# Will this change to a Trainium2 kernel pass its check?

The kernel runs 3 model parts in a row (ditxl, bertb, codegen350) on the 8 cores of one Trainium2 chip. It is written with Tile and Bass and kept as a source tree under src/, which a build step joins into one file. The check builds it, runs it in the instruction-level simulator with the race detector on, and compares the outputs with a reference. The source before the change passes.

## The change

~~~diff
--- a/src/codegen350/mix.py
+++ b/src/codegen350/mix.py
@@ -18,9 +18,9 @@
             same = mask[:].rearrange("p (b h) -> p b h", h=MY_HEADS).unsqueeze(1).broadcast_to([128, BLOCKS, BLOCK_SEQS, MY_HEADS])
             env.nc.vector.tensor_tensor(pm[:, m, :, parity, :, :], w, same, op=MUL)
     turn_blocks(env, "acc", [p4[:, i, :, :, :].rearrange("b r h s -> b (r h s)") for i in range(2 * PAIRS)], 128, put, rows=SEQS)
-def run(env):
+def run(env, role):
     nc, pm = env.nc, env.buf("c_pm")
-    ps = env.bank("acc")[:, 0 : BLOCKS * 16].rearrange("p (n c) -> p n c", c=16)
+    ps = env.bank(role)[:, 0 : BLOCKS * 16].rearrange("p (n c) -> p n c", c=16)
     for m in range(PAIRS):
         for n in range(BLOCKS):
             values = env.buf(f"c_values{n // (BLOCKS // 2)}")[:, n % (BLOCKS // 2), m * 128 : (m + 1) * 128]
--- a/src/common/ffn.py
+++ b/src/common/ffn.py
@@ -30,7 +30,9 @@
         env.pipeline.run(bank, ps, pairs, engine, lambda: copy(view[:, :, m, :], ps.rearrange("p (s t) -> p s t", s=8)), part)
 def total(env, role, parts, n):
     ps = env.bank(role)[:, 0:n]
-    for r in range(8):
+    add(env, ps, parts, range(8))
+    return ps
+def add(env, ps, parts, cores):
+    for r in cores:
         env.nc.tensor.matmul(ps, lhsT=env.buf("ident")[:], rhs=parts[:, r, :], start=r == 0, stop=r == 7)
-    return ps
 
--- a/src/ditxl/ffn.py
+++ b/src/ditxl/ffn.py
@@ -10,8 +10,18 @@
     ffn.down(env, env.buf("d_w_down"), env.buf(f"d_hid{n}"), FFN_K, KT, env.buf(f"d_part{n}")[:], role, rhythm, ms)
 def send(env, n):
     env.exchange.scatter(env.buf(f"in_y{n}")[:], env.buf(f"d_part{n}")[:], "R p S f -> S p R f")
+def by_feature(ps):
+    return ps.rearrange("p (k t) -> p k t", t=OWN)
 def total(env, n, role="row"):
-    return ffn.total(env, role, env.buf(f"in_y{n}"), KT * OWN).rearrange("p (k t) -> p k t", t=OWN)
+    return by_feature(ffn.total(env, role, env.buf(f"in_y{n}"), KT * OWN))
+class Total:
+    def __init__(self, env, n, role):
+        self.env, self.parts, self.ps = env, env.buf(f"in_y{n}"), env.bank(role)[:, 0 : KT * OWN]
+    def first(self):
+        ffn.add(self.env, self.ps, self.parts, range(0, 4))
+    def second(self):
+        ffn.add(self.env, self.ps, self.parts, range(4, 8))
+        return by_feature(self.ps)
 def finish(env, n, ps):
     nc, t = env.nc, env.buf(f"d_t{n}")
     nc.vector.tensor_tensor(t[:], ps, wide(env.buf("d_mod")[:, 5 * KT : 6 * KT]), op=MUL)
--- a/src/ditxl/plan.py
+++ b/src/ditxl/plan.py
@@ -37,7 +37,7 @@
         out += [Buf(f"d_q{h}", (128, TOKENS), BF16, "start", "ffA"), Buf(f"d_k{h}", (128, TOKENS), BF16, "start", "ffA")]
     spans = {
         "A": (("attA", "attA"), ("attA", "oA"), ("oA", "oA"), ("oA", "oA"), ("ffA", "ffA"), ("ffA", "bo")),
-        "B": (("oA", "ffA"), ("ffA", "bx"), ("bx", "bx"), ("bx", "bx"), ("bo", "cx"), ("cout", "cout")),
+        "B": (("oA", "ffA"), ("ffA", "bx"), ("bx", "bx"), ("bx", "bx"), ("bo", "cx"), ("cmix", "cmix")),
     }
     for n, (att, mix, o, norm, ff, y) in spans.items():
         wide = (128, KT, OWN)
@@ -59,7 +59,7 @@
             Buf(f"d_part{n}", (128, 8, KT * OWN), BF16, ff[0], y[0]),
             Buf(f"d_t{n}", wide, F32, y[0], y[0]),
             Buf(f"d_y{n}", wide, BF16, *y),
-            Buf(f"d_rows{n}", (OWN, WIDTH), BF16, *{"A": ("batt", "cx"), "B": ("cout", "cout")}[n]),
+            Buf(f"d_rows{n}", (OWN, WIDTH), BF16, *{"A": ("batt", "cx"), "B": ("cmix", "cout")}[n]),
         ]
     return out
 VECTOR_ROWS = 2 + 2 + 9 + 4 + 1 + 9
--- a/src/schedule.py
+++ b/src/schedule.py
@@ -188,23 +188,26 @@
     c_qkv.spread_queries(env)
     c_qkv.new_score(env)
     c_ffn.up(env, (2,))
+    half_b = ffn.Total(env, "B", "acc")
+    half_b.first()
     env.enter("cscore")
     scores.matmuls(env)
     c_ffn.up(env, (3,))
     env.tables.use(LN_EXP)
     scores.softmax(env)
     down.ffn()
+    sums = half_b.second()
     env.enter("cmix")
     mix.new_value(env)
     mix.turn(env, mix.spread(env))
+    ffn.finish(env, "B", sums)
     c_out.new_share(env, down.halves)
-    mix.run(env)
-    env.enter("cout")
-    c_out.share(env, down.halves)
-    ffn.finish(env, "B", ffn.total(env, "B", "fill"))
+    mix.run(env, "fill")
     out.turn(env, "B", "acc", [env.nc.vector.tensor_copy, env.nc.scalar.copy])
     out.send(env, "B")
     out.store(env, "B", 0)
+    env.enter("cout")
+    c_out.share(env, down.halves)
     c_out.finish(env)
     c_out.store(env)
 
~~~

## Review

The diff moves the FFN total for "B" into bank "acc", split around scores.matmuls and scores.softmax, and moves the calls after it in src/schedule.py. Which phases, banks and calls stand around lines 150 to 215 of src/schedule.py before the change?

~~~text
$ cat -n src/schedule.py | sed -n '150,215p'
150	    cache.turn_keys(env, range(9, 13))
151	    out.turn(env, "A", "fill", [env.nc.vector.tensor_copy, env.nc.scalar.copy])
152	    warm(env, 4)
153	    env.enter("bo")
154	    b_oproj.project(env)
155	    keys = lambda lo, hi: lambda: cache.turn_keys(env, range(lo, hi))
156	    b_oproj.send(env, (keys(13, 15), keys(15, 17)))
157	    ffn.up(env, "B", ms=[0, 1, 2, 3])
158	    cache.turn_keys(env, range(17, 22))
159	    out.send(env, "A")
160	    env.enter("bff")
161	    b_ffn.up(env, [0])
162	    env.stream.gate(env.last_matmul)
163	    out.store(env, "A", 1)
164	    b_ffn.up(env, [1, 2])
165	    b_ffn.down(env)
166	    ffn.up(env, "B", ms=[4])
167	    env.tables.use(LN_EXP)
168	    ffn.down(env, "B", "fill", ms=range(0, 4))
169	    down = lambda *ms: lambda: ffn.down(env, "B", "fill", "AD", ms)
170	    b_ffn.finish(env, (down(4), down(5), down(6)))
171	def codegen(env):
172	    env.enter("cx")
173	    b_out.turn(env)
174	    norm.receive(env)
175	    ffn.down(env, "B", "fill", ms=(7, 8))
176	    ffn.send(env, "B")
177	    b_out.send(env)
178	    cache.turn_keys(env, range(22, 24))
179	    norm.stats(env)
180	    down = c_ffn.Down(env)
181	    norm.run(env, lambda: (warm(env, 4), down.residual()))
182	    env.stream.gate(env.last_matmul)
183	    c_plan.cache_loads(env, "v", "c_values")
184	    b_out.store(env)
185	    env.enter("cqkv")
186	    c_qkv.run(env)
187	    c_ffn.up(env, (0, 1))
188	    c_qkv.spread_queries(env)
189	    c_qkv.new_score(env)
190	    c_ffn.up(env, (2,))
191	    env.enter("cscore")
192	    scores.matmuls(env)
193	    c_ffn.up(env, (3,))
194	    env.tables.use(LN_EXP)
195	    scores.softmax(env)
196	    down.ffn()
197	    env.enter("cmix")
198	    mix.new_value(env)
199	    mix.turn(env, mix.spread(env))
200	    c_out.new_share(env, down.halves)
201	    mix.run(env)
202	    env.enter("cout")
203	    c_out.share(env, down.halves)
204	    ffn.finish(env, "B", ffn.total(env, "B", "fill"))
205	    out.turn(env, "B", "acc", [env.nc.vector.tensor_copy, env.nc.scalar.copy])
206	    out.send(env, "B")
207	    out.store(env, "B", 0)
208	    c_out.finish(env)
209	    c_out.store(env)
~~~

Lines 185 to 209 showed that the old total ran in cout with bank "fill", while scores.matmuls, c_ffn.up, scores.softmax and down.ffn now lie between the two halves of the "acc" total, and mix.turn between the second half and ffn.finish. From the role names "acc" and "fill" in the diff: which lines in src/ take a bank by role, and where is bank defined?

~~~text
$ grep -rnE '"acc"|"fill"|def bank|\.bank\(|ROLES|BANKS' src
src/ditxl/mod.py:5:    ps = env.bank("row")[:, 0:KT]
src/ditxl/mod.py:18:        out = env.bank(role)[0:1, 0:step]
src/ditxl/mod.py:26:    view = env.bank(role)[:, 0 : this.chunks * 8].rearrange("p (c r) -> p c r", r=8)
src/ditxl/ffn.py:5:def up(env, n, role="acc", ms=None, later=None):
src/ditxl/ffn.py:9:def down(env, n, role="acc", rhythm="AD", ms=None):
src/ditxl/qkv.py:12:def features(env, name, half, heads=range(MY_HEADS), rhythm="AD", role="acc"):
src/ditxl/qkv.py:20:def values(env, tiles, rhythm="A", role="fill"):
src/ditxl/qkv.py:23:        ps = env.bank(role)[:, 0:MY_WIDTH]
src/ditxl/ln1.py:34:        turn_blocks(env, "acc", blocks, 128, lambda ps: out.affine(dst, ps, gain[:, KT + k : KT + k + 1], mod[:, k : k + 1]))
src/ditxl/ln1.py:40:        turn_blocks(env, "fill", blocks, 128, lambda ps: env.nc.vector.tensor_copy(out[:, lo:hi, :], ps), rows=2 * OWN)
src/ditxl/oproj.py:18:        att = env.bank(role)[:, 0 : len(ms) * OWN].rearrange("p (k t) -> p k t", t=OWN)
src/schedule.py:15:ROLES = {"acc": [(b, 1) for b in range(4)], "big": [(0, 2), (2, 2)], "pv": [(4, 1)], "row": [(5, 1)], "fill": [(6, 1), (7, 1)], "duo": [(6, 2), (4, 2)], "six": [(b, 1) for b in (0, 1, 2, 3, 6, 7)]}
src/schedule.py:22:        arena = Arena(tc, sbuf, psum, PHASES, bufs, ROLES, SBUF_BYTES)
src/schedule.py:94:    mod.run(env, 2, "fill")
src/schedule.py:97:    oproj.turn_mix(env, "A", "fill")
src/schedule.py:100:    oproj.project(env, "A", "fill", lambda: late_modulation(env))
src/schedule.py:102:    qkv.features(env, "q", 0, [0], "D", "acc")
src/schedule.py:128:    env.vectors.turn("b", "fill")
src/schedule.py:129:    env.vectors.turn("c", "fill")
src/schedule.py:143:    oproj.turn_mix(env, "B", "fill")
src/schedule.py:144:    oproj.project(env, "B", "fill")
src/schedule.py:151:    out.turn(env, "A", "fill", [env.nc.vector.tensor_copy, env.nc.scalar.copy])
src/schedule.py:168:    ffn.down(env, "B", "fill", ms=range(0, 4))
src/schedule.py:169:    down = lambda *ms: lambda: ffn.down(env, "B", "fill", "AD", ms)
src/schedule.py:175:    ffn.down(env, "B", "fill", ms=(7, 8))
src/schedule.py:204:    ffn.finish(env, "B", ffn.total(env, "B", "fill"))
src/schedule.py:205:    out.turn(env, "B", "acc", [env.nc.vector.tensor_copy, env.nc.scalar.copy])
src/common/warm.py:7:def warm(env, n, role="fill"):
src/common/warm.py:8:    ps = env.bank(role)[:, 0:512]
src/common/arena.py:66:    def bank(self, role, dtype=F32):
src/common/transposes.py:4:    ps = env.bank(role, BF16)
src/common/vectors.py:21:        ps = env.bank(role, BF16)[:, 0 : n + n % 2]
src/common/env.py:8:    def bank(self, role, dtype=None):
src/common/env.py:9:        return self.arena.bank(role) if dtype is None else self.arena.bank(role, dtype)
src/common/linear.py:10:        ps = env.bank(role)[0:length, 0:n]
src/common/attention.py:8:        ps = env.bank(role)[:, 0 : chunks * 512].rearrange("p (c n) -> p c n", n=512)
src/common/attention.py:14:    ps = env.bank(role)
src/common/attention.py:25:        ps = env.bank(role).rearrange("p (c n) -> p c n", n=512)
src/common/attention.py:31:    ps = env.bank(role)[:, 0 : Q_TILES * (width + 1)].rearrange("p (i e) -> p i e", e=width + 1)
src/common/ffn.py:5:def up(env, w, h_all, n_k, my_hidden, bias, hid, role="acc", ms=None, later=None):
(62 lines in all)
~~~

Line 15 of src/schedule.py showed "acc" rotating over banks 0 to 3, "big" over pairs of the same banks and "six" over 0, 1, 2, 3, 6, 7; src/common/arena.py:66 defines bank. How does arena.py choose the next bank, and what happens to a tile that still awaits writes when its bank is taken again?

~~~text
$ cat -n src/common/arena.py | sed -n '1,80p'
1	from dataclasses import dataclass
2	from src.common.types import BF16, F32, P
3	ALIGN = 64
4	BANK_BYTES = 2048
5	@dataclass(frozen=True)
6	class Buf:
7	    name: str
8	    shape: tuple
9	    dtype: object
10	    first: str
11	    last: str
12	    @property
13	    def bytes(self):
14	        n = 4 if self.dtype == F32 else 2
15	        for d in self.shape[1:]:
16	            n *= d
17	        return -(-n // ALIGN) * ALIGN
18	def lay_out(bufs, order):
19	    span = {b.name: (order[b.first], order[b.last]) for b in bufs}
20	    assert len(span) == len(bufs), "two buffers of one name"
21	    length = lambda b: span[b.name][1] - span[b.name][0]
22	    keys = [
23	        lambda b: (-b.bytes, b.name),
24	        lambda b: (-length(b), -b.bytes, b.name),
25	        lambda b: (-b.bytes * (1 + length(b)), b.name),
26	        lambda b: (b.bytes < 4096, -length(b), -b.bytes, b.name),
27	        lambda b: (b.bytes < 4096, span[b.name][0], -b.bytes, b.name),
28	    ]
29	    return min((first_fit(sorted(bufs, key=k), span) for k in keys), key=lambda at: max(at[b.name] + b.bytes for b in bufs))
30	def first_fit(bufs, span):
31	    done, at = [], {}
32	    for b in bufs:
33	        lo, hi = span[b.name]
34	        assert lo <= hi, b.name
35	        busy = sorted((at[c.name], at[c.name] + c.bytes) for c in done if span[c.name][0] <= hi and lo <= span[c.name][1])
36	        pos = 0
37	        for start, end in busy:
38	            if pos + b.bytes <= start:
39	                break
40	            pos = max(pos, end)
41	        at[b.name] = pos
42	        done.append(b)
43	    return at
44	class Arena:
45	    def __init__(self, tc, sbuf_pool, psum_pool, stages, bufs, roles, limit):
46	        self.tc, self.sbuf_pool, self.psum_pool = tc, sbuf_pool, psum_pool
47	        self.order = {s: i for i, s in enumerate(stages)}
48	        self.bufs = {b.name: b for b in bufs}
49	        self.at = lay_out(bufs, self.order)
50	        self.top = max(self.at[b.name] + b.bytes for b in bufs)
51	        assert self.top <= limit, f"the SBUF plan needs {self.top} of {limit} bytes"
52	        self.tiles, self.by_tensor, self.stage = {}, {}, stages[0]
53	        self.roles, self.turn = roles, {r: 0 for r in roles}
54	    def enter(self, stage):
55	        self.stage = stage
56	    def __getitem__(self, name):
57	        b = self.bufs[name]
58	        now = self.order[self.stage]
59	        assert self.order[b.first] <= now <= self.order[b.last], f"{name} used in {self.stage}, planned {b.first}..{b.last}"
60	        if name not in self.tiles:
61	            tile = self.tiles[name] = self.sbuf_pool.tile(list(b.shape), b.dtype, name=name, offset=self.at[name])
62	            self.by_tensor[tile.tensor.name] = tile
63	        return self.tiles[name]
64	    def whole(self, ap):
65	        return self.by_tensor[ap.tensor.name]
66	    def bank(self, role, dtype=F32):
67	        banks = self.roles[role]
68	        first, n = banks[self.turn[role] % len(banks)]
69	        self.turn[role] += 1
70	        cols = n * BANK_BYTES // (2 if dtype == BF16 else 4)
71	        return self.psum_pool.tile([P, cols], dtype, name=f"{role}{first}", offset=first * BANK_BYTES)
~~~

Lines 66 to 71 of src/common/arena.py showed each bank call making a fresh tile at a fixed offset, by a per-role counter alone, so other roles' tiles can land on the open "acc" bank. Scores run between the halves, and mix.new_value and mix.turn between the second half and ffn.finish: which lines of src/codegen350 take banks, turns or pipelines?

~~~text
$ grep -rnE 'bank\(|turn_blocks\(|turn\(|role|pipeline|six|big|duo|pv|linear|ffn\.' src/codegen350
src/codegen350/mix.py:12:def turn(env, p4):
src/codegen350/mix.py:20:    turn_blocks(env, "acc", [p4[:, i, :, :, :].rearrange("b r h s -> b (r h s)") for i in range(2 * PAIRS)], 128, put, rows=SEQS)
src/codegen350/mix.py:23:    ps = env.bank("acc")[:, 0 : BLOCKS * 16].rearrange("p (n c) -> p n c", c=16)
src/codegen350/mix.py:40:    turn_blocks(env, "acc", [vp[:].rearrange("b h e -> b (h e)")], 128, copy, rows=SEQS)
src/codegen350/norm.py:29:        turn_blocks(env, "acc", [by_k[:, k, :], by_k[:, k + 1, :]], 128, put)
src/codegen350/ffn.py:2:from src.common.linear import project, tiles
src/codegen350/ffn.py:13:        self.env, self.halves = env, [env.bank(role)[0:SEQS, 0:512] for role in ("pv", "row")]
src/codegen350/cache.py:11:        ps, keys = env.bank("fill", BF16)[:, 0:512], env.buf(f"c_keys{n // HALF_BLOCKS}")
src/codegen350/scores.py:8:    ps = env.bank("acc")[:, 0 : SEQS * 4].rearrange("p (b g) -> p b g", g=4)
src/codegen350/scores.py:18:    ps = env.bank("acc")[0:SEQS, 0:256].rearrange("p (i c) -> p i c", i=2)
src/codegen350/qkv.py:2:from src.common.linear import accumulate
src/codegen350/qkv.py:7:    ps = env.bank("acc")[0:SEQS, 0 : 3 * MY_WIDTH]
src/codegen350/qkv.py:26:    ps = env.bank("acc")[:, 0 : MY_HEADS * SEQS].rearrange("p (h b) -> p h b", b=SEQS)
src/codegen350/out.py:19:        ps = env.bank("acc")[0:OWN, 0:512]
~~~

The grep showed "acc" taken at scores.py:8 and :18, mix.py:20, :23 and :40, norm.py:29, qkv.py:7 and :26, out.py:19, while down.ffn holds "pv" and "row" (ffn.py:13). Following scores.py:8 and :18: how many "acc" tiles does scores take between first and second, and who reads them?

~~~text
$ cat -n src/codegen350/scores.py | sed -n '1,60p'
1	from src.codegen350.config import HEAD, MY_HEADS, PAIRS, SCALE, SEQS
2	from src.common.ordering import side_by_side
3	from src.common.tables import LN_EXP
4	from src.common.types import ACT, ADD, MAX, SUB, X_AXIS, XY_AXIS
5	NEW, TOP, SHIFT, P_NEW, TOTAL, RECIP, W_NEW = range(7)
6	def matmuls(env):
7	    nc, s1 = env.nc, env.buf("c_s1")
8	    ps = env.bank("acc")[:, 0 : SEQS * 4].rearrange("p (b g) -> p b g", g=4)
9	    for b in range(SEQS):
10	        nc.tensor.matmul(ps[:, b, :], lhsT=env.buf("c_keysT")[:, b, :], rhs=env.buf("c_qb")[:, b, :, :].rearrange("p h i -> p (h i)"), start=True, stop=True)
11	    halves = []
12	    for h, copy in ((0, nc.vector.tensor_copy), (1, nc.scalar.copy)):
13	        rows = slice(h * HEAD, (h + 1) * HEAD)
14	        halves.append(copy(s1[rows, :, :], ps[rows, :, 2 * h : 2 * h + 2].rearrange("p b i -> p i b")))
15	    side_by_side(env, *halves)
16	def softmax(env):
17	    nc, s1, new, p = env.nc, env.buf("c_s1"), env.buf("c_new"), env.buf("c_p")
18	    ps = env.bank("acc")[0:SEQS, 0:256].rearrange("p (i c) -> p i c", i=2)
19	    for parity in range(2):
20	        nc.tensor.transpose(ps[:, parity, :], s1[:, parity, :], env.buf("ident32")[:])
21	    by_head = ps.rearrange("p i (h c) -> p h i c", h=MY_HEADS)
22	    nc.vector.reduce_max(new[:, TOP, :], by_head, axis=XY_AXIS)
23	    nc.vector.tensor_tensor(new[:, TOP, :], new[:, TOP, :], new[:, NEW, :], op=MAX)
24	    nc.vector.tensor_scalar_mul(new[:, SHIFT, :], new[:, TOP, :], -SCALE)
25	    env.tables.use(LN_EXP)
26	    for h in range(MY_HEADS):
27	        out = p[:, :, h, :].rearrange("b (i m) s -> b i m s", i=2)
28	        scores = by_head[:, h, :, :].rearrange("b i (m s) -> b i m s", m=PAIRS)
29	        nc.scalar.activation(out, scores, ACT.Exp, bias=new[:, SHIFT, h : h + 1], scale=SCALE, accum_out=new[:, TOTAL, h : h + 1])
30	    nc.vector.tensor_tensor(new[:, P_NEW, :], new[:, NEW, :], new[:, TOP, :], op=SUB)
31	    nc.scalar.activation(new[:, P_NEW, :], new[:, P_NEW, :], ACT.Exp, scale=SCALE)
32	    nc.vector.tensor_tensor(new[:, TOTAL, :], new[:, TOTAL, :], new[:, P_NEW, :], op=ADD)
33	    nc.vector.reciprocal(new[:, RECIP, :], new[:, TOTAL, :])
~~~

scores.py took one "acc" tile at line 8 and one at line 18. Between them stands c_ffn.up(env, (3,)) from line 193 of src/schedule.py, and codegen350/ffn.py:13 showed the "pv" and "row" halves. What does codegen350/ffn.py pass to its up-projection, and which tiles does down.ffn use?

~~~text
$ cat -n src/codegen350/ffn.py | sed -n '1,45p'
1	from src.codegen350.config import KT, MY_HIDDEN, SEQS, SKIP
2	from src.common.linear import project, tiles
3	from src.common.tables import GELU
4	from src.common.types import ACT
5	def up(env, ms):
6	    nc, h, hid, ks = env.nc, env.buf("c_h"), env.buf("c_hid"), [(k, 128) for k in range(KT)]
7	    evac = lambda m, ps: nc.scalar.activation(hid[:, m, :], ps, ACT.Gelu_apprx_tanh, bias=env.vectors.col("c_b_up", m))
8	    for m in ms:
9	        env.tables.use(GELU)
10	        project(env, "fill", env.buf("c_w_up"), lambda k, rows: h[:, k, SKIP:], [tiles(MY_HIDDEN)[m]], ks, SEQS, lambda i, ps: evac(m, ps))
11	class Down:
12	    def __init__(self, env):
13	        self.env, self.halves = env, [env.bank(role)[0:SEQS, 0:512] for role in ("pv", "row")]
14	    def residual(self):
15	        env, nc = self.env, self.env.nc
16	        for c, ps in enumerate(self.halves):
17	            cols = slice(c * 512, (c + 1) * 512)
18	            nc.tensor.matmul(ps, lhsT=env.buf("eighths")[0:1, 0:SEQS], rhs=env.buf("c_b_down")[0:1, cols], start=True, stop=False)
19	            nc.tensor.matmul(ps, lhsT=env.buf("ident")[:, SKIP:], rhs=env.buf("c_x8")[:, cols], start=False, stop=False)
20	    def ffn(self):
21	        for c, ps in enumerate(self.halves):
22	            for k in range(4):
23	                rhs = self.env.buf("c_w_down")[:, k, c * 512 : (c + 1) * 512]
24	                self.env.nc.tensor.matmul(ps, lhsT=self.env.buf("c_hid")[:, k, :], rhs=rhs, start=False, stop=False)
~~~

The grep also listed mix.py:20 and :40 as "acc" takers, which the changed schedule runs after half_b.second() and before ffn.finish reads sums. How many "acc" tiles do mix.new_value and mix.turn take, and what reads or writes them?

~~~text
$ cat -n src/codegen350/mix.py | sed -n '1,45p'
1	from src.codegen350.config import BLOCKS, BLOCK_SEQS, HEAD, MY_HEADS, PAIRS, SEQS
2	from src.codegen350.scores import P_NEW, RECIP, W_NEW
3	from src.common.ordering import side_by_side
4	from src.common.transposes import turn_blocks
5	from src.common.types import MUL
6	def spread(env):
7	    nc, new, p, p4 = env.nc, env.buf("c_new"), env.buf("c_p"), env.buf("c_p4")
8	    for h in range(MY_HEADS):
9	        copies = p[:, :, h, :].unsqueeze(2).broadcast_to([SEQS, 2 * PAIRS, 4, 16])
10	        nc.vector.tensor_scalar_mul(p4[:, :, :, h, :], copies, new[:, RECIP, h : h + 1])
11	    return p4
12	def turn(env, p4):
13	    pm, mask = env.buf("c_pm"), env.buf("mask")
14	    def put(ps):
15	        for i in [parity * PAIRS + m for m in range(PAIRS) for parity in range(2)]:
16	            parity, m = divmod(i, PAIRS)
17	            w = ps[:, i, :].rearrange("p (n b) -> p n b", b=BLOCK_SEQS).unsqueeze(3).broadcast_to([128, BLOCKS, BLOCK_SEQS, MY_HEADS])
18	            same = mask[:].rearrange("p (b h) -> p b h", h=MY_HEADS).unsqueeze(1).broadcast_to([128, BLOCKS, BLOCK_SEQS, MY_HEADS])
19	            env.nc.vector.tensor_tensor(pm[:, m, :, parity, :, :], w, same, op=MUL)
20	    turn_blocks(env, "acc", [p4[:, i, :, :, :].rearrange("b r h s -> b (r h s)") for i in range(2 * PAIRS)], 128, put, rows=SEQS)
21	def run(env):
22	    nc, pm = env.nc, env.buf("c_pm")
23	    ps = env.bank("acc")[:, 0 : BLOCKS * 16].rearrange("p (n c) -> p n c", c=16)
24	    for m in range(PAIRS):
25	        for n in range(BLOCKS):
26	            values = env.buf(f"c_values{n // (BLOCKS // 2)}")[:, n % (BLOCKS // 2), m * 128 : (m + 1) * 128]
27	            rhs = pm[:, m, n, :, :, :].rearrange("p i b h -> p (i b h)")
28	            nc.tensor.matmul(ps[:, n, :], lhsT=values, rhs=rhs, start=m + n == 0, stop=m == PAIRS - 1, skip_group_check=True)
29	    mixT, halves = env.buf("c_mixT"), []
30	    for parity, copy in ((0, nc.vector.tensor_copy), (1, nc.scalar.copy)):
31	        rows = slice(parity * HEAD, (parity + 1) * HEAD)
32	        src = ps[rows, :, parity * 8 : (parity + 1) * 8].rearrange("p n (b h) -> p h n b", h=MY_HEADS)
33	        halves.append(copy(mixT[rows, :, :].rearrange("p h (n b) -> p h n b", b=BLOCK_SEQS), src))
34	    side_by_side(env, *halves)
35	def new_value(env):
36	    nc, new, vp = env.nc, env.buf("c_new"), env.buf("c_vp")
37	    nc.vector.tensor_tensor(new[:, W_NEW, :], new[:, P_NEW, :], new[:, RECIP, :], op=MUL)
38	    nc.vector.tensor_tensor(vp[:], env.buf("c_val")[:], new[:, W_NEW, :].unsqueeze(2).broadcast_to([SEQS, MY_HEADS, HEAD]), op=MUL)
39	    copy = lambda ps: nc.scalar.copy(env.buf("c_vpT")[:], ps[:, 0, :])
40	    turn_blocks(env, "acc", [vp[:].rearrange("b h e -> b (h e)")], 128, copy, rows=SEQS)
~~~

codegen350/ffn.py:10 showed c_ffn.up on "fill", so "acc" is taken by half_b, scores.py:8 and :18, mix.py:40, then mix.py:20, with sums still unread. If each takes one bank, the fifth is half_b's. From turn_blocks at mix.py:20 and :40: where is it defined, and how many banks does it take?

~~~text
$ grep -rnE . src/common/transposes.py
1:from src.common.types import BF16, P
2:def turn_blocks(env, role, ins, width, copy, rows=P):
3:    nc, ident = env.nc, env.buf("ident")
4:    ps = env.bank(role, BF16)
5:    view = ps[0:width, 0 : len(ins) * rows].rearrange("p (n r) -> p n r", r=rows)
6:    for i, block in enumerate(ins):
7:        env.last_matmul = nc.tensor.transpose(view[:, i, :], block, ident[0:rows, 0:rows])
8:    copy(view)
~~~

From the psum_pool.tile call with an explicit offset at src/common/arena.py:71: which lines in lib/concourse say what a new tile at an occupied offset does to the older tile, whether it waits for release, is ordered by overlap, or is refused?

~~~text
$ grep -rnE 'overlap|release|offset: int|stale|deadlock' lib/concourse/tile.py
(library or docs, not printed)
~~~

transposes.py:4 takes one bank per turn_blocks, so mix.py:20 reaches half_b's bank before ffn.finish reads sums. lib/concourse/tile.py:88 to 93 (slots never seeded) and 2720 to 2735 (free banks and bytes) do not state the rule. What do the docs say of a tile placed over another at an offset and used later?

~~~text
$ grep -rnE 'offset=|same (bytes|slot|offset|address)|after (its|the) (slot|release|tile)|released|reuse' docs
(library or docs, not printed)
~~~

The docs grep pointed to docs/trainium-docs/programming-models/02-tile.md lines 48 to 65, where a tile at an offset gets a wait before its first write and a deadlock stop is mentioned. Does that wait cover users of the earlier tile that come later in program order, such as ffn.finish reading sums after mix.turn?

~~~text
$ cat -n docs/trainium-docs/programming-models/02-tile.md | sed -n '46,66p'
(library or docs, not printed)
~~~

Line 48 showed that a tile's first write waits for the last use of earlier-written tiles on its bytes; it does not separately state later-traced uses. Does src/ fix the engine order with manual_schedule, named in docs/SKILL.md:167, and which phases hold in_yB, d_mod and ident?

~~~text
$ grep -rnE 'manual_schedule|in_y|"d_mod"|Buf\("ident"|^PHASES|TileContext|psum_pool\(' src
src/main.py:10:def tile_stack_ditxl_bertb_codegen350_kernel(tc: tile.TileContext, ins: dict, outs: list) -> None:
src/ditxl/plan.py:11:        Buf("d_mod", (128, 6 * KT), F32, "qkv", "cout"),
src/ditxl/mod.py:25:    nc, rows, mod, this = env.nc, env.buf(f"in_mod{part}"), env.buf("d_mod"), MOD_PARTS[part]
src/ditxl/mod.py:34:    gain, mod = env.buf("d_gain"), env.buf("d_mod")
src/ditxl/mod.py:37:    nc, gain, mod = env.nc, env.buf("d_gain"), env.buf("d_mod")
src/ditxl/ffn.py:12:    env.exchange.scatter(env.buf(f"in_y{n}")[:], env.buf(f"d_part{n}")[:], "R p S f -> S p R f")
src/ditxl/ffn.py:14:    return ffn.total(env, role, env.buf(f"in_y{n}"), KT * OWN).rearrange("p (k t) -> p k t", t=OWN)
src/ditxl/ffn.py:17:    nc.vector.tensor_tensor(t[:], ps, wide(env.buf("d_mod")[:, 5 * KT : 6 * KT]), op=MUL)
src/ditxl/ln1.py:29:    xn, h, mod, gain = env.buf("d_xn"), env.buf("d_h"), env.buf("d_mod"), env.buf("d_gain")
src/ditxl/oproj.py:14:    nc, mod, mixT, w = env.nc, env.buf("d_mod"), env.buf(f"d_mixT{n}"), env.buf("d_w_o")
src/ditxl/oproj.py:28:    nc, mod, gain = env.nc, env.buf("d_mod"), env.buf("d_gain")
src/schedule.py:14:PHASES = ["start", "mod", "qkv", "attA", "oA", "ffA", "bx", "batt", "bo", "bff", "cx", "cqkv", "cscore", "cmix", "cout", "end"]
src/schedule.py:21:    with tc.sbuf_pool(name="arena", bufs=1) as sbuf, tc.psum_pool(name="banks", bufs=1) as psum:
src/schedule.py:27:        with Exchange(env, landing, inboxes.PUSHES) as env.exchange, tc.manual_schedule(engines={PE_QUEUE, ACT_QUEUE, DVE_QUEUE}):
src/common/constants.py:7:        Buf("ident", (P, P), BF16, first, last),
src/inboxes.py:13:            Buf(f"in_y{n}", (128, 8, ditxl.KT * ditxl.OWN), BF16, "start", last),
src/bertb/ffn.py:11:    env.exchange.scatter(env.buf("in_yA")[:, :, 0 : KT * OWN], part[:], "R p S f -> S p R f")
src/bertb/ffn.py:13:    parts = env.buf("in_yA")[:, :, 0 : KT * OWN]
~~~

src/schedule.py:27 showed manual_schedule on PE_QUEUE, ACT_QUEUE and DVE_QUEUE; inboxes.py:13 starts in_yB at "start", its last phase unshown; d_mod reaches cout; ident's bounds stayed unshown. The fifth "acc" tile, at mix.py:20, falls on the bank of sums before ffn.finish. One question left for the check is whether that stops the build.

## Verdict

1. The change sums FFN "B" in an "acc" bank: first half before scores.matmuls, second after down.ffn, and ffn.finish reads it after mix.new_value and mix.turn. Before, schedule.py:204 summed in "fill" and finish followed at once.
2. schedule.py:15 gives "acc" banks 0 to 3, and arena.py:66-71 rotates by a counter without regard to live tiles. With half_b on bank k, scores.py:8 takes k+1, scores.py:18 k+2, mix.py:40 k+3 and mix.py:20 k+4 (mod 4), which is k. c_ffn.up takes "fill" (codegen350/ffn.py:10); the down halves were taken earlier (line 13).
3. 02-tile.md:48 makes the first write of the new tile wait for the last use of the older one. That use is ffn.finish, a vector instruction on ps (ditxl/ffn.py:17), traced after mix.turn.
4. The put of mix.turn is also on vector (mix.py:19) and needs the transposes. schedule.py:27 has manual_schedule for DVE_QUEUE and PE_QUEUE, so likely finish cannot pass put. Transposes wait for finish, finish stands behind put, put waits for the transposes: a cycle. This weighs most.
5. Accumulation on bank k is not interrupted: second comes before k+4.
6. Open: SBUF placement of d_tB, d_yB and d_rowsB in cmix, the last phase of in_yB, and the order of the moved sends; likely secondary to the cycle.

Forecast: deadlock.

## The check

~~~text
tile_stack_ditxl_bertb_codegen350.py: 46 modules, 1544 lines
E   concourse.bass_interp.DeadlockException: Deadlock detected!
E   Tile acc0_3679 (needed by I-3680, InstMatmult from src/common/transposes.py:7) is waiting for a slot of tag 'offset=0 bytes=2048 bufs=1 align_bytes=32' of pool 'banks' (bufs=1); all of that tag's slots are held by acc0_3527.
E   If the tiles on a line above must be live at the same time, raise bufs= for their tag or give some of them another tag.
E   If tiles on the same bytes must be live at the same time, give one of them other bytes, for example with offset= or a larger ring window.
Core 0 deadlocked waiting for tile slot acc0_3679 (space=PSUM, bytes=262144, tag=Some("offset=0 bytes=2048 bufs=1 align_bytes=32_banks_98")) in I-3680
(cores stuck: [0]; every core's waits and its program are in check.log)
1 failed
~~~

## Finding the cause

The check stopped the build at acc0_3679, needed by a matmul of transposes.py:7, with the slot held by acc0_3527. To tie both tiles to lines: what does check.log print on these two tiles and on the instructions around them?

~~~text
$ grep -rnE 'acc0_3679|acc0_3527|I-3680|deadlock|wait.*for' check.log
3:Core 0, ins I-3681, InstMatmult from src/common/transposes.py:7 deadlocked waiting for instruction I-3680, InstMatmult from src/common/transposes.py:7 to start in instruction I-3681
4:Core 0, ins I-3682, InstMatmult from src/common/transposes.py:7 deadlocked waiting for instruction I-3681, InstMatmult from src/common/transposes.py:7 to start in instruction I-3682
5:Core 0, ins I-3682, InstMatmult from src/common/transposes.py:7 deadlocked waiting for instruction I-3680, InstMatmult from src/common/transposes.py:7 to start in instruction I-3682
6:Core 0, ins I-3683, InstMatmult from src/common/transposes.py:7 deadlocked waiting for instruction I-3682, InstMatmult from src/common/transposes.py:7 to start in instruction I-3683
7:Core 0, ins I-3683, InstMatmult from src/common/transposes.py:7 deadlocked waiting for instruction I-3680, InstMatmult from src/common/transposes.py:7 to start in instruction I-3683
8:Core 0, ins I-3683, InstMatmult from src/common/transposes.py:7 deadlocked waiting for instruction I-3681, InstMatmult from src/common/transposes.py:7 to start in instruction I-3683
9:Core 0, ins I-3684, InstMatmult from src/common/transposes.py:7 deadlocked waiting for instruction I-3680, InstMatmult from src/common/transposes.py:7 to start in instruction I-3684
10:Core 0, ins I-3684, InstMatmult from src/common/transposes.py:7 deadlocked waiting for instruction I-3682, InstMatmult from src/common/transposes.py:7 to start in instruction I-3684
11:Core 0, ins I-3684, InstMatmult from src/common/transposes.py:7 deadlocked waiting for instruction I-3681, InstMatmult from src/common/transposes.py:7 to start in instruction I-3684
12:Core 0, ins I-3684, InstMatmult from src/common/transposes.py:7 deadlocked waiting for instruction I-3683, InstMatmult from src/common/transposes.py:7 to start in instruction I-3684
13:Core 0, ins I-3685, InstMatmult from src/common/transposes.py:7 deadlocked waiting for instruction I-3680, InstMatmult from src/common/transposes.py:7 to start in instruction I-3685
14:Core 0, ins I-3685, InstMatmult from src/common/transposes.py:7 deadlocked waiting for instruction I-3684, InstMatmult from src/common/transposes.py:7 to start in instruction I-3685
15:Core 0, ins I-3685, InstMatmult from src/common/transposes.py:7 deadlocked waiting for instruction I-3682, InstMatmult from src/common/transposes.py:7 to start in instruction I-3685
16:Core 0, ins I-3685, InstMatmult from src/common/transposes.py:7 deadlocked waiting for instruction I-3681, InstMatmult from src/common/transposes.py:7 to start in instruction I-3685
17:Core 0, ins I-3685, InstMatmult from src/common/transposes.py:7 deadlocked waiting for instruction I-3683, InstMatmult from src/common/transposes.py:7 to start in instruction I-3685
18:Core 0, ins I-3686, InstMatmult from src/common/transposes.py:7 deadlocked waiting for instruction I-3683, InstMatmult from src/common/transposes.py:7 to start in instruction I-3686
[cut]
~~~

The held and the wanted slot are both bank 0 of "acc". From the diff, ffn.finish is the reader that keeps the sums alive: what do the lines of src/ditxl/ffn.py after the hunk read and write, and does anything in them depend on mix.turn?

~~~text
$ cat -n src/ditxl/ffn.py | sed -n '1,45p'
1	from src.common import ffn
2	from src.common.types import ADD, MUL
3	from src.ditxl.config import FFN_K, KT, MY_HIDDEN, OWN
4	from src.ditxl.oproj import wide
5	def up(env, n, role="acc", ms=None, later=None):
6	    h_all = env.buf(f"in_x{n}")[:].rearrange("p r (k t) -> p r k t", k=KT)
7	    bias = lambda m: env.vectors.col("d_b_up", m) if m < 4 else env.vectors.col("d_b_up_rest", 0)
8	    ffn.up(env, env.buf("d_w_up"), h_all, KT, MY_HIDDEN, bias, env.buf(f"d_hid{n}"), role, ms, later)
9	def down(env, n, role="acc", rhythm="AD", ms=None):
10	    ffn.down(env, env.buf("d_w_down"), env.buf(f"d_hid{n}"), FFN_K, KT, env.buf(f"d_part{n}")[:], role, rhythm, ms)
11	def send(env, n):
12	    env.exchange.scatter(env.buf(f"in_y{n}")[:], env.buf(f"d_part{n}")[:], "R p S f -> S p R f")
13	def by_feature(ps):
14	    return ps.rearrange("p (k t) -> p k t", t=OWN)
15	def total(env, n, role="row"):
16	    return by_feature(ffn.total(env, role, env.buf(f"in_y{n}"), KT * OWN))
17	class Total:
18	    def __init__(self, env, n, role):
19	        self.env, self.parts, self.ps = env, env.buf(f"in_y{n}"), env.bank(role)[:, 0 : KT * OWN]
20	    def first(self):
21	        ffn.add(self.env, self.ps, self.parts, range(0, 4))
22	    def second(self):
23	        ffn.add(self.env, self.ps, self.parts, range(4, 8))
24	        return by_feature(self.ps)
25	def finish(env, n, ps):
26	    nc, t = env.nc, env.buf(f"d_t{n}")
27	    nc.vector.tensor_tensor(t[:], ps, wide(env.buf("d_mod")[:, 5 * KT : 6 * KT]), op=MUL)
28	    nc.vector.tensor_tensor(env.buf(f"d_y{n}")[:], t[:], env.buf(f"d_x2{n}")[:], op=ADD)
~~~

ffn.finish follows mix.turn in the changed src/schedule.py. From the call c_out.share, which the change reordered: which banks, buffers and exchanges does src/codegen350/out.py use?

~~~text
$ grep -rnE . src/codegen350/out.py
1:from src.codegen350.config import MY_HEADS, OWN, SEQS
2:def new_share(env, halves):
3:    for c, ps in enumerate(halves):
4:        env.nc.tensor.matmul(ps, lhsT=env.buf("c_vpT")[:], rhs=env.buf("c_w_o")[:, c * 512 : (c + 1) * 512], start=False, stop=False)
5:def share(env, halves):
6:    nc, part, parts = env.nc, env.buf("c_part"), env.buf("in_rows")
7:    copies = (nc.vector.tensor_copy, nc.scalar.copy)
8:    for c, ps in enumerate(halves):
9:        cols = slice(c * 512, (c + 1) * 512)
10:        for h in range(MY_HEADS):
11:            nc.tensor.matmul(ps, lhsT=env.buf("c_mixT")[:, h, :], rhs=env.buf("c_w_o2")[:, h, cols], start=False, stop=h == MY_HEADS - 1)
12:        copies[c](part[:, cols], ps)
13:    env.exchange.scatter(parts[:], part[:], "R (S t) f -> S (R t) f", S=8)
14:def finish(env):
15:    nc, parts, rows = env.nc, env.buf("in_rows"), env.buf("c_rows")
16:    copies = (nc.vector.tensor_copy, nc.scalar.copy)
17:    for c in range(2):
18:        cols = slice(c * 512, (c + 1) * 512)
19:        ps = env.bank("acc")[0:OWN, 0:512]
20:        nc.tensor.matmul(ps, lhsT=env.buf("pick16")[0:SEQS, :], rhs=parts[:, cols], start=True, stop=True)
21:        copies[c](rows[:, cols], ps)
22:    last = env.buf("in_last")
23:    env.exchange.to_first(last[:], lambda r: last[r * OWN : (r + 1) * OWN, :], rows[:])
24:def store(env):
25:    env.stream.store(env.outs[2][:, :], env.buf("in_last")[:], cond=env.stream.pid == 0)
~~~

src/codegen350/out.py takes an "acc" tile at line 19 for each of two column halves. From out.turn, out.send and out.store, moved ahead of c_out.share: what does src/ditxl/out.py do with d_yB and d_rowsB?

~~~text
$ grep -rnE . src/ditxl/out.py
1:from src.common.outputs import rows_of, send_tokens, store_image
2:from src.ditxl.config import HALF, KT, OWN
3:def turn(env, n, role, copies):
4:    rows_of(env, role, env.buf(f"d_y{n}"), KT, OWN, env.buf(f"d_rows{n}"), copies)
5:def send(env, n):
6:    send_tokens(env, env.boxes[f"d{n}"], env.buf(f"d_rows{n}")[:])
7:def store(env, n, half):
8:    store_image(env, env.boxes[f"d{n}"], env.outs[0][half * HALF : (half + 1) * HALF, :])
~~~

The earlier grep showed src/inboxes.py:13, where the last phase of in_yB is a variable. Which phase is it, so that the reads of it in cqkv and cscore lie inside its span?

~~~text
$ grep -rnE . src/inboxes.py
1:from src.bertb import config as bertb
2:from src.codegen350 import config as codegen
3:from src.common.arena import Buf
4:from src.common.types import BF16, F32
5:from src.ditxl import config as ditxl
6:PUSHES = 18
7:def bufs():
8:    out = [Buf(f"in_mod{part}", (8, ditxl.MOD_PARTS[part].cols), F32, "start", "oA") for part in (1, 2)]
9:    for n, last in (("A", "cx"), ("B", "cout")):
10:        out += [
11:            Buf(f"in_mix{n}", (ditxl.OWN, 8, ditxl.MY_WIDTH), BF16, "start", last),
12:            Buf(f"in_x{n}", (128, 8, ditxl.KT * ditxl.OWN), BF16, "start", last),
13:            Buf(f"in_y{n}", (128, 8, ditxl.KT * ditxl.OWN), BF16, "start", last),
14:        ]
15:    return out + [Buf(n, (codegen.SEQS, codegen.WIDTH), BF16, "start", "cout") for n in ("in_rows", "in_last")]
16:def dram(nc):
17:    shapes = {"dA": (ditxl.HALF, ditxl.WIDTH), "dB": (ditxl.HALF, ditxl.WIDTH), "b": (bertb.TOKENS, bertb.WIDTH)}
18:    return {n: nc.dram_tensor(f"box_{n}", list(s), BF16) for n, s in shapes.items()}
~~~

check.log shows mix.py:19 on I-3688 waiting for the transposes I-3680 to I-3687; ditxl/ffn.py:27-28 read sums, d_mod and d_x2B, nothing of mix.turn; src/inboxes.py:9 and :13 hold in_yB until cout. Do the plan's spans in src/ditxl/plan.py allow finish to run in cmix, d_x2B included?

~~~text
$ cat -n src/ditxl/plan.py | sed -n '36,66p'
36	    for h in range(MY_HEADS):
37	        out += [Buf(f"d_q{h}", (128, TOKENS), BF16, "start", "ffA"), Buf(f"d_k{h}", (128, TOKENS), BF16, "start", "ffA")]
38	    spans = {
39	        "A": (("attA", "attA"), ("attA", "oA"), ("oA", "oA"), ("oA", "oA"), ("ffA", "ffA"), ("ffA", "bo")),
40	        "B": (("oA", "ffA"), ("ffA", "bx"), ("bx", "bx"), ("bx", "bx"), ("bo", "cx"), ("cmix", "cmix")),
41	    }
42	    for n, (att, mix, o, norm, ff, y) in spans.items():
43	        wide = (128, KT, OWN)
44	        out += [
45	            Buf(f"d_p{n}0", (128, KEY_TILES, 384), BF16, *att),
46	            Buf(f"d_p{n}1", (128, KEY_TILES, 384), BF16, *att),
47	            Buf(f"d_negmax{n}", (128, MY_HEADS, HALF_TT), BF16, *att),
48	            Buf(f"d_recip{n}", (128, MY_HEADS, HALF_TT), F32, *att),
49	            Buf(f"d_mix{n}", (128, HALF_TT, MY_WIDTH), BF16, *mix),
50	            Buf(f"d_mixT{n}", wide, BF16, *o),
51	            Buf(f"d_xb{n}", wide, F32, "oA", o[1]),
52	            Buf(f"d_x2{n}", wide, F32, o[0], y[0]),
53	            Buf(f"d_low{n}", wide, BF16, o[0], norm[1]),
54	            Buf(f"d_c{n}", wide, F32, *norm),
55	            Buf(f"d_sq{n}", wide, BF16, *norm),
56	            Buf(f"d_rstd{n}", (128, OWN), F32, *norm),
57	            Buf(f"d_h2{n}", wide, BF16, norm[0], ff[0]),
58	            Buf(f"d_hid{n}", (128, 5, 384), BF16, *ff),
59	            Buf(f"d_part{n}", (128, 8, KT * OWN), BF16, ff[0], y[0]),
60	            Buf(f"d_t{n}", wide, F32, y[0], y[0]),
61	            Buf(f"d_y{n}", wide, BF16, *y),
62	            Buf(f"d_rows{n}", (OWN, WIDTH), BF16, *{"A": ("batt", "cx"), "B": ("cmix", "cout")}[n]),
63	        ]
64	    return out
65	VECTOR_ROWS = 2 + 2 + 9 + 4 + 1 + 9
66	def vectors(ins):
~~~

ditxl/out.py:1 and :6 send tokens through src/common/outputs.py, and the change puts this send ahead of the scatter at codegen350/out.py:13. From send_tokens and rows_of: which banks and exchanges stand in src/common/outputs.py?

~~~text
$ grep -rnE . src/common/outputs.py
1:from src.common.transposes import turn_blocks
2:def rows_of(env, role, y, n_k, tokens, rows, copies, step=5):
3:    for n, lo in enumerate(range(0, n_k, step)):
4:        ks = range(lo, min(lo + step, n_k))
5:        dst = rows[:, lo * 128 : (lo + len(ks)) * 128].rearrange("t (k p) -> t k p", p=128)
6:        turn_blocks(env, role, [y[:, k, :] for k in ks], tokens, lambda ps: copies[n % len(copies)](dst, ps))
7:def send_tokens(env, image, rows):
8:    slots = image.rearrange("(i r j) f -> r i j f", r=8, j=16)
9:    env.exchange.to_first(image[:, :], lambda r: slots[r], rows)
10:def store_image(env, image, out):
11:    env.stream.store(out, image[:, :], cond=env.stream.pid == 0)
~~~

A transposes.py:7 matmul wants acc0_3679 while acc0_3527 holds bank 0. From these two tile names in the check's output: which other instruction lines does check.log name as waiting on this slot or tied to ditxl/ffn.py or common/ffn.py?

~~~text
$ grep -rnE 'ditxl/ffn.py:27|acc0_3527|common/ffn.py:3[0-9].*complete' check.log
123:Core 0, ins I-3697, InstTensorTensor from src/ditxl/ffn.py:27 deadlocked waiting for instruction I-3695, InstTensorTensor from src/codegen350/mix.py:19 to start in instruction I-3697
124:Core 0, ins I-3699, InstTensorTensor from src/ditxl/ffn.py:28 deadlocked waiting for instruction I-3697, InstTensorTensor from src/ditxl/ffn.py:27 to complete in instruction I-3699
2789:Core 0, ins I-4991, BassTilePoolBoundary (release boundary of pool banks) from src/schedule.py:21 deadlocked waiting for instruction I-3697, InstTensorTensor from src/ditxl/ffn.py:27 to complete in instruction I-4991
2960:Core 0, ins I-4992, BassTilePoolBoundary (release boundary of pool arena) from src/schedule.py:21 deadlocked waiting for instruction I-3697, InstTensorTensor from src/ditxl/ffn.py:27 to complete in instruction I-4992
3408:Core 0, ins I-5635, BassTileRelease from test_sim_stack_ditxl_bertb_codegen350.py::865 deadlocked waiting for instruction I-3697, InstTensorTensor from src/ditxl/ffn.py:27 to complete in instruction I-5635
3514:Core 0, ins I-5919, BassTileRelease from test_sim_stack_ditxl_bertb_codegen350.py::865 deadlocked waiting for instruction I-3697, InstTensorTensor from src/ditxl/ffn.py:27 to complete in instruction I-5919
3646:Core 0, ins I-5931, BassTileRelease from test_sim_stack_ditxl_bertb_codegen350.py::865 deadlocked waiting for instruction I-3697, InstTensorTensor from src/ditxl/ffn.py:27 to complete in instruction I-5931
6759:E   Tile acc0_3679 (needed by I-3680, InstMatmult from src/common/transposes.py:7) is waiting for a slot of tag 'offset=0 bytes=2048 bufs=1 align_bytes=32' of pool 'banks' (bufs=1); all of that tag's slots are held by acc0_3527.
~~~

src/ditxl/plan.py:40 and :52 to :62 keep d_x2B, d_tB, d_yB and d_rowsB usable in cmix, and outputs.py:9 sends through exchange.to_first. check.log lines 31 and 123 show put and finish in the cycle. Does reading the sums before mix.turn let the build order everything, and do the outputs then agree?

The message names acc0_3679, needed by the transpose I-3680 (transposes.py:7), against acc0_3527, which holds bank 0. After half_b, "acc" goes to scores.py:8, scores.py:18, mix.py:40 and mix.py:20; src/schedule.py:15 lists four banks, so the fourth take after half_b returns to its bank. The change traced ffn.finish, the reader of sums, after mix.turn. check.log line 31 has mix.py:19 (I-3688) waiting for the transposes, and line 123 has ditxl/ffn.py:27 (I-3697) waiting for mix.py:19 (I-3695) to start, since manual_schedule keeps the vector order. The transposes wait for the bank that I-3697 would free, so the cycle closes.

~~~diff
--- a/src/schedule.py
+++ b/src/schedule.py
@@ -199,8 +199,8 @@
     sums = half_b.second()
     env.enter("cmix")
     mix.new_value(env)
+    ffn.finish(env, "B", sums)
     mix.turn(env, mix.spread(env))
-    ffn.finish(env, "B", sums)
     c_out.new_share(env, down.halves)
     mix.run(env, "fill")
     out.turn(env, "B", "acc", [env.nc.vector.tensor_copy, env.nc.scalar.copy])
~~~

The build likely orders all instructions, because finish reads bank 0 ahead of put on the vector engine and the transposes of mix.turn then get the bank. The outputs likely agree with the reference. The moved send of "B" ahead of the scatter of c_out.share is the part least examined.

~~~text
tile_stack_ditxl_bertb_codegen350.py: 46 modules, 1544 lines
Relative error of output 0 in the simulator: 2.297e-03
Relative error of output 1 in the simulator: 4.240e-03
Relative error of output 2 in the simulator: 5.763e-03
1 passed
~~~

The fix was run again with one part left out at a time (lines of the changed kernel):
- src/schedule.py:202: needed; without it: E   AssertionError: Releasing unallocated Tile BassTileRelease(name='I-5930', opcode='TileRelease', engine=EngineType.SP, debug=OpDebugInfo(op_name=None, tensorizer_id=None, filename='
- src/schedule.py:203: needed; without it: E   concourse.bass_interp.DeadlockException: Deadlock detected!

## Why

The changed kernel deadlocked at the build. half_b takes an "acc" bank; src/codegen350/scores.py:8 and :18, mix.py:40 and mix.py:20 take the next four, and src/schedule.py:15 gives "acc" four banks, so mix.turn came back to the bank of sums. Its transposes waited for the slot held by acc0_3527. ffn.finish (src/ditxl/ffn.py:27), which reads sums, was traced after mix.turn and waited for a mix.py:19 instruction to start; mix.py:19 reads what those transposes write. With ffn.finish moved ahead of mix.turn and nothing else altered, the check passed; with the later call also kept, it ended in a deadlock again.

In the failing version, mix.turn took the bank of the "B" total before ffn.finish was traced; in the source before the change and in the version that passed, ffn.finish was traced before any further tile took that bank.

Read before the verdict: src/schedule.py:150-215, src/common/arena.py:1-80, src/codegen350/scores.py:1-60, src/codegen350/ffn.py:1-45, src/codegen350/mix.py:1-45, docs/trainium-docs/programming-models/02-tile.md:46-66.
